# Will this change to a Trainium2 kernel pass its check?

The kernel runs 3 model parts in a row (starcoder3, gmlpb, pe) on the 8 cores of one Trainium2 chip. It is written with Tile and Bass and kept as a source tree under src/, which a build step joins into one file. The check builds it, runs it in the instruction-level simulator with the race detector on, and compares the outputs with a reference. The source before the change passes.

## The change

~~~diff
--- a/src/gmlpb/layer.py
+++ b/src/gmlpb/layer.py
@@ -21,10 +21,10 @@
 def buffers(k, b):
     m = k.mem
     return [m[f"gm_{name}"][:] for name in (f"h{b}0", f"h{b}1", f"allstats{b}", f"zr{b}0", f"zr{b}1")]
-def block(k, b, x, meet, late):
+def block(k, b, x, meet, low, high):
     m = k.mem
     rows.stats(k, b, x)
-    k.rest.fill("gm_norm")
+    k.rest.fill(f"gm_norm{b}")
     rows.turn(k, b, x)
     for half in range(2):
         meet.gather(m[f"gm_h{b}{half}"][:], m[f"gm_h_own{half}"][:], "R q b t -> S q b R t")
@@ -32,21 +32,24 @@
         down.send(k, meet, "low", range(TILES, TILES + 1))
     rows.add_bias(k, b, x)
     positions.constants(k, b)
-    k.rest.fill("gm_h")
+    if b:
+        k.rest.sums(5)
+    k.rest.fill(f"gm_h{b}")
     features.gates(k, b)
     stats, all_ = m["gm_stats"][:].rearrange("p t s -> p (t s)"), m[f"gm_allstats{b}"][:]
     meet.gather(all_.rearrange("p c t s -> p c (t s)"), stats, "R p f -> S p R f")
     if b:
-        late()
+        high.send(meet)
+    else:
+        k.rest.send(meet, range(1))
     features.values(k, b)
     pe_layer.early_loads(k, ("qkv", "o")[b], f"gm_allstats{b}")
-    if b == 0:
-        down.last_low_rows(k, 3)
-        late()
     if b:
         enter.tables(k)
         k.rest.fill("gm_stats1")
     else:
+        down.last_low_rows(k, 3)
+        low.send(meet)
         for half in range(2):
             positions.transpose(k, 1, half)
             k.rest.fill(f"gm_stats0{half}")
@@ -54,15 +57,18 @@
     features.mix(k, b)
     features.send(k, b, meet)
     k.rest.fill(f"gm_parts{b}")
+    if b == 0:
+        k.sends.hold(["gm_zr01"])
+        k.rest.send(meet, range(1, 2))
 def run(k):
     rows_ = lambda t: k.mem["sc_y0" if t < TILES else "sc_y0_last"][16 * t : 16 * t + 16, :]
-    low = Output(k, "y0_low", rows_, 512, k.outs[0][:, 0:512], range(TILES + 1))
-    outs = buffers(k, 0) + buffers(k, 1) + [k.mem[f"sc_low_recv{TILES}"][:]] + k.rest.buffers(range(2)) + [low.all[:]]
-    with meeting(k, outs, n=len(outs) - 1, phases=2, roots=1) as meet:
-        block(k, 0, lambda: k.mem["sc_y0"][0:ROWS, :], meet, lambda: low.send(meet))
+    low, high = Output(k, "y0_low", rows_, 512, k.outs[0][:, 0:512], range(TILES + 1)), k.rest.output(range(2))
+    outs = buffers(k, 0) + buffers(k, 1) + [k.mem[f"sc_low_recv{TILES}"][:]] + k.rest.buffers(range(2))
+    with meeting(k, outs + [low.all[:], high.all[:]], phases=2, roots=2) as meet:
+        block(k, 0, lambda: k.mem["sc_y0"][0:ROWS, :], meet, low, high)
         meet.phase_over()
         pe_layer.early_loads(k, "tables", "gm_zr01")
         rows.collect(k, 0, "gm_x")
-        block(k, 1, lambda: k.mem["gm_x"][:], meet, lambda: k.rest.send(meet, range(2)))
-    return low
+        block(k, 1, lambda: k.mem["gm_x"][:], meet, low, high)
+    return [low, high]
 
--- a/src/pe/attend.py
+++ b/src/pe/attend.py
@@ -33,10 +33,10 @@
         if i == 2:
             scaled.append(scale(k, 0))
         t, one = divmod(i - HEADS - 2, HEADS)
-        if extra and i >= 7:
+        if extra:
             others = [lambda mixed, work=extra.pop(0): work(banks)]
         else:
-            others = [lambda mixed: idle(k, (5, 4, 3, 3, 2)[min(i, 4)], banks)]
+            others = [lambda mixed: idle(k, 3 if i < 4 else 2, banks)]
         return ([lambda mixed: project(t, one, mixed)] if 0 <= t < TILES else []) + others
     def mixed_out(t):
         return m["pe_mix"][:, P * t : P * t + P], k.bank(OUT)[:, 0:P]
--- a/src/pe/layer.py
+++ b/src/pe/layer.py
@@ -11,8 +11,9 @@
     k.stream.hold([behind])
     k.stream.send([{"tables": loads.tables, "qkv": loads.w_qkv, "o": lambda k: loads.weights(k, "o")}[name](k)])
 def late_loads(k):
+    k.stream.hold(["pe_h1"])
     k.stream.send([loads.repeated(k, "pe_scales", ("ls_a", "ls_m")), loads.repeated(k, "pe_bias", ("b_o", "b_down"))])
-    k.stream.send([loads.weights(k, "down"), loads.weights(k, "up")])
+    k.stream.send([loads.weights(k, "up")] + loads.w_down(k))
 def send_parts(k, meet, pieces):
     for t, j in pieces:
         meet.scatter_rows((k.mem[f"pe_recv{t}{j}"][:], k.mem[f"pe_part{t}{j}"][:]))
@@ -25,33 +26,31 @@
     halves = [m[f"pe_out{j}"] for j in range(COLS)]
     y2 = LastOutput(k, halves, lambda t, cols: m[f"pe_y{cols.start // 512}"][16 * t : 16 * t + 16, :], k.outs[2], range(TILES))
     recv = [m[f"pe_recv{t}{j}"][:] for t in range(TILES) for j in range(COLS)]
-    high = [k.rest.output(range(2))] + [k.rest.output(range(t, t + 1)) for t in range(2, 5)]
+    high = [k.rest.output(range(t, t + 1)) for t in range(2, 5)]
     roots = [one.all[:] for one in (y1, *high)] + [half[:] for half in halves]
     outs = [m[f"pe_h{i}"][:] for i in range(2)] + recv + [m[f"pe_h2{i}"][:] for i in range(2)] + roots
     n = len(outs) + len(recv) + 2
     rows.collect(k, 1, "gm_y")
-    with meeting(k, outs + k.rest.buffers(range(2, 5)), n=n, phases=2, roots=len(roots)) as meet:
+    with meeting(k, outs + k.rest.buffers(range(2, 5)), n=n, phases=3, roots=len(roots)) as meet:
         k.rest.fill("pe_norm")
         enter.stats(k)
         enter.norm(k)
         gather(k, meet, "pe_h")
         k.rest.send(meet, range(2, 4))
+        meet.phase_over()
         y1.send(meet)
         k.rest.fill("pe_h")
         late_loads(k)
-        k.rest.sums(5)
         for one in (*before, y1):
             one.write()
         qkv.run(k)
         table(k, ACT.Exp)
+        attend.run(k, k.rest.pieces(3))
         k.rest.send(meet, range(4, 5))
+        send_parts(k, meet, [(t, j) for t in range(TILES) for j in range(COLS)])
+        k.rest.sums(5)
+        k.sends.hold([f"pe_recv{TILES - 1}{COLS - 1}"])
         high[0].send(meet)
-        attend.run(k, k.rest.pieces(3))
-        send_parts(k, meet, [(t, j) for t in range(TILES) for j in range(COLS)])
-        k.rest.sums(2)
-        k.sends.hold([f"pe_recv{TILES - 1}{COLS - 1}"])
-        high[1].send(meet)
-        high[0].write()
         owned.base(k, 0, lambda cols: m["gm_y"][0:48, :])
         warm(k, 6, "pe_parts")
         with section(k, "pe_mid"):
@@ -67,11 +66,11 @@
         meet.phase_over()
         with section(k, "pe_scale"):
             owned.scale(k, 1)
-        for one in high[2:]:
+        for one in high[1:]:
             one.send(meet)
         owned.base(k, 1, lambda cols: m["pe_x4"][:, cols])
         warm(k, 18, "pe_h2")
-        for one in high[1:]:
+        for one in high:
             one.write()
         with section(k, "pe_mlp"):
             banks, parts = Ring([0, 1, 2, 3]), Parts(k, Ring([4, 5, 6, 7]))
--- a/src/pe/loads.py
+++ b/src/pe/loads.py
@@ -13,6 +13,10 @@
     return "pe_wqkv", [(out[:, :, P * i : P * i + P], tiles(k.ins[f"pe_w_{name}"])) for i, name in enumerate("qkv")]
 def weights(k, name):
     return f"pe_w{name}", [(k.mem[f"pe_w{name}"][:], tiles(k.ins[f"pe_w_{name}"]))]
+def w_down(k):
+    w, half = tiles(k.ins["pe_w_down"]), [k.mem[f"pe_wdown{i}"] for i in range(2)]
+    n = half[0].shape[1]
+    return [(f"pe_wdown{i}", [(half[i][:], w[:, n * i : n * i + n, :])]) for i in range(2)]
 def tables(k):
     out = k.mem["pe_rot_raw"]
     return "pe_rot_raw", [(out[:, i], k.ins["pe_" + n].rearrange("(i p) d -> p i d", p=P)) for i, n in enumerate(("cos", "sin"))]
--- a/src/pe/mlp.py
+++ b/src/pe/mlp.py
@@ -22,6 +22,6 @@
     for j in range(COLS):
         for t in range(TILES):
             cols = slice(512 * j, 512 * j + 512)
-            pairs = [(m["pe_hid"][:, b, P * t : P * t + P], m["pe_wdown"][:, b, cols]) for b in range(UP_BLOCKS)]
+            pairs = [(m["pe_hid"][:, b, P * t : P * t + P], m[f"pe_wdown{b // 2}"][:, b % 2, cols]) for b in range(UP_BLOCKS)]
             parts.group(f"pe_part{t}{j}", m[f"pe_part{t}{j}"][:], pairs, ready)
 
--- a/src/pe/owned.py
+++ b/src/pe/owned.py
@@ -14,9 +14,10 @@
             cols = slice(512 * j, 512 * j + 512)
             k.DVE.mark(k.dve.tensor_tensor(m["pe_x4"][:, cols], before(cols), m["pe_bias"][:, which, cols], OP.add))
 def scale(k, which):
-    w = k.mem[("pe_wo", "pe_wdown")[which]]
-    for b in range(w.shape[1]):
-        point = k.DVE.mark(k.dve.tensor_tensor(w[:, b, :], w[:, b, :], k.mem["pe_scales"][:, which, :], OP.mult))
+    for name in (["pe_wo"], ["pe_wdown0", "pe_wdown1"])[which]:
+        w = k.mem[name]
+        for b in range(w.shape[1]):
+            point = k.DVE.mark(k.dve.tensor_tensor(w[:, b, :], w[:, b, :], k.mem["pe_scales"][:, which, :], OP.mult))
     return point
 def collect_piece(k, j, out, banks):
     m, bank, cols = k.mem, banks.take(k.PE), slice(512 * j, 512 * j + 512)
--- a/src/pe/plan.py
+++ b/src/pe/plan.py
@@ -1,14 +1,15 @@
 from src.common.kern import BF16, F32
 from src.pe.config import COLS, HALF, KT, ROWS, TILES, TOKENS, UP_BLOCKS, WIDTH
-from src.starcoder3.plan import RA, RB, RC, RD, RE, RF, SLOT
+from src.starcoder3.plan import RA, RB, RC, RD, SLOT
 def place(k, places):
     at, s = k.mem.place, places["att"]
     at("pe_wqkv", [128, KT, 384], BF16, RC, ("gm_1", "pe_in"))
     at("pe_wo", [128, 1, WIDTH], BF16, RC + 2 * SLOT, ("gm_1", "pe_att"))
-    at("pe_wup", [128, KT, 512], BF16, RE + 8192, ("pe_in", "pe_mlp"))
-    at("pe_wdown", [128, UP_BLOCKS, WIDTH], BF16, RF, ("pe_in", "pe_mlp"))
-    at("pe_scales", [128, 2, WIDTH], BF16, RF + 8192, ("pe_att", "pe_mlp"))
-    at("pe_bias", [ROWS, 2, WIDTH], BF16, RF + 12288, ("pe_att", "pe_mlp"))
+    at("pe_wup", [128, KT, 512], BF16, RD + 27648, ("pe_in", "pe_mlp"))
+    for i in range(2):
+        at(f"pe_wdown{i}", [128, UP_BLOCKS // 2, WIDTH], BF16, RB + 2 * i * SLOT + 1024, ("pe_in", "pe_mlp"))
+    at("pe_scales", [128, 2, WIDTH], BF16, RC + 3 * SLOT + 1024, ("pe_in", "pe_mlp"))
+    at("pe_bias", [ROWS, 2, WIDTH], BF16, RC + SLOT + 1024, ("pe_in", "pe_mlp"))
     at("pe_rot_raw", [128, 2, TILES, 32], BF16, RC + 2 * SLOT + 4096, ("gm_1", "pe_in"))
     at("pe_rot_wide", [128, 2, TILES, 128], BF16, RC + 2 * SLOT + 4480, ("gm_1", "pe_in"))
     at("pe_cos", [128, TOKENS], BF16, RC + 4 * SLOT, ("gm_1", "pe_in"))
@@ -35,10 +36,10 @@
             at(f"pe_part{t}{j}", [128, 512], BF16, RA + 12800 + 2048 * t + 1024 * j, ("pe_att", "pe_mlp"))
             at(f"pe_recv{t}{j}", [128, 512], BF16, RA + 18944 + 2048 * t + 1024 * j, ("pe_in", "pe_mlp"))
     at("pe_x4", [ROWS, WIDTH], F32, RA + 25088, ("pe_mid", "pe_mlp"))
-    at("pe_n2", [ROWS, WIDTH], BF16, RD + 29696, ("pe_mid", "pe_mid"))
+    at("pe_n2", [ROWS, WIDTH], BF16, RA, ("pe_mid", "pe_mid"))
     at("pe_hid", [128, UP_BLOCKS, TOKENS], BF16, places["mix"] + 768, ("pe_mlp", "pe_mlp"))
     for j in range(COLS):
-        at(f"pe_y{j}", [ROWS, 512], BF16, RD + 31744 + 1024 * j, ("pe_mlp", "end"))
+        at(f"pe_y{j}", [ROWS, 512], BF16, RA + 2048 + 1024 * j, ("pe_mlp", "end"))
         at(f"pe_out{j}", [128, TILES, 512], BF16, RB + SLOT + 3072 * j, ("pe_in", "end"))
     assert COLS == 2
 
--- a/src/schedule.py
+++ b/src/schedule.py
@@ -16,8 +16,8 @@
     k.sends = Stream(k, "pool", k.pool, 0)
     with k.tc.manual_schedule():
         program(k)
-GAPS = {"low0": 1, "low1": 1, "gm_norm": 2, "gm_h": 3, "gm_stats00": 1, "gm_stats01": 1, "gm_stats1": 2}
-GAPS |= {"gm_parts0": 2, "gm_parts1": 2, "pe_norm": 2, "pe_h": 3}
+GAPS = {"low0": 1, "low1": 1, "gm_norm0": 2, "gm_h0": 3, "gm_stats00": 1, "gm_stats01": 1, "gm_parts0": 2}
+GAPS |= {"gm_norm1": 2, "gm_h1": 1, "gm_stats1": 2, "gm_parts1": 2, "pe_norm": 2, "pe_h": 2}
 def program(k):
     k.rest = Rest(k, GAPS)
     setup.identity(k)
@@ -25,6 +25,5 @@
     layer.queries(k)
     layer.attention(k)
     layer.mlp(k)
-    low = gm_layer.run(k)
-    pe_layer.run(k, [low])
+    pe_layer.run(k, gm_layer.run(k))
 
--- a/src/starcoder3/plan.py
+++ b/src/starcoder3/plan.py
@@ -30,7 +30,7 @@
         at(f"sc_recv{t}", [128, WIDTH], BF16, RC + SLOT * t, ("sc_att", "sc_collectA"))
         at(f"sc_low_part{t}", [128, 512], BF16, RB + SLOT * t, ("sc_upB", "gm_0"))
         at(f"sc_low_recv{t}", [128, 512], BF16, RC + SLOT * t, ("sc_upA", "gm_0"))
-        at(f"sc_high_part{t}", [128, 512 * (COLS - 1)], BF16, RB + SLOT * t + 1024, ("gm_0", "gm_1" if t < 2 else "pe_in"))
+        at(f"sc_high_part{t}", [128, 512 * (COLS - 1)], BF16, RB + SLOT * t + 1024, ("gm_0", "gm_1" if t < 3 else "pe_att"))
         at(f"sc_high_recv{t}", [128, 512 * (COLS - 1)], BF16, RD + 5120 * t, ("gm_0" if t < 2 else "pe_in", "end"))
     at("sc_affine", [128, 4, KT], F32, places["end"] + 2560, ("start", "sc_upA"))
     at("vec_rows1", [128, 128], BF16, places["end"] + 2944, ("start", "sc_upA"))
@@ -49,7 +49,7 @@
     for b in range(UP_BLOCKS):
         base, first = (RE, "sc_att") if b < 3 else (RF, "sc_upA")
         at(f"sc_wdlow{b}", [128, 512], BF16, base + SLOT * (b % 3), (first, "gm_0"))
-        at(f"sc_wdhigh{b}", [128, WIDTH - 512], BF16, base + SLOT * (b % 3) + 1024, (first, "gm_1"))
+        at(f"sc_wdhigh{b}", [128, WIDTH - 512], BF16, base + SLOT * (b % 3) + 1024, (first, "pe_att"))
 def first_norm(at):
     at("sc_x_0", [ROWS, WIDTH // 2], BF16, RC, ("start", "sc_ln1"))
     at("sc_x_1", [ROWS, WIDTH // 2], BF16, RB + 4 * SLOT, ("start", "sc_ln1"))
--- a/src/starcoder3/rest.py
+++ b/src/starcoder3/rest.py
@@ -35,9 +35,13 @@
             banks.over(k)
         self.summed = steps.stop
     def pieces(self, n):
-        steps = range(self.summed, self.summed + n)
-        self.summed = steps.stop
-        return [lambda banks, i=i: down.high_rows(self.k, (A, B)[i // PIECES], 1 + i % PIECES, banks) for i in steps]
+        groups, parts = range(self.made, self.made + n), []
+        self.made = groups.stop
+        def piece(banks, g):
+            if not parts:
+                parts.append(Parts(self.k, banks, ("act",)))
+            down.group(self.k, parts[0], g // PIECES, 1 + g % PIECES)
+        return [lambda banks, g=g: piece(banks, g) for g in groups]
     def output(self, tiles):
         k = self.k
         chunk = A if tiles.start < B.first else B
~~~

## Review

No result has been printed yet; the change moves several tiles and splits output rounds between phases. The question for this listing is which files src/ contains and where the memory placement, streams and meetings are likely defined.

~~~text
$ wc -l src/*
     1 src/NAME
   206 src/build.py
    41 src/common/arena.py
    68 src/common/attention.py
    11 src/common/collect.py
    28 src/common/consts.py
    55 src/common/exchange.py
    29 src/common/flip.py
    53 src/common/kern.py
    24 src/common/norm_rows.py
    49 src/common/order.py
    25 src/common/parts.py
    23 src/common/root.py
    26 src/common/rope.py
    11 src/common/rows.py
    58 src/common/setup.py
    11 src/common/softmax.py
    22 src/common/stream.py
    30 src/common/vectors.py
    35 src/common/weave.py
     7 src/gmlpb/config.py
    80 src/gmlpb/features.py
    67 src/gmlpb/layer.py
    38 src/gmlpb/loads.py
    40 src/gmlpb/plan.py
    37 src/gmlpb/positions.py
    30 src/gmlpb/rows.py
     7 src/main.py
    51 src/pe/attend.py
     9 src/pe/config.py
    33 src/pe/enter.py
    88 src/pe/layer.py
    18 src/pe/loads.py
    26 src/pe/mlp.py
    44 src/pe/owned.py
    43 src/pe/plan.py
    47 src/pe/qkv.py
    29 src/schedule.py
    19 src/shards.py
     3 src/stages.py
    63 src/starcoder3/attend.py
    24 src/starcoder3/config.py
    40 src/starcoder3/down.py
    35 src/starcoder3/kv.py
   133 src/starcoder3/layer.py
    59 src/starcoder3/ln1.py
    41 src/starcoder3/loads.py
    84 src/starcoder3/plan.py
    70 src/starcoder3/q.py
    38 src/starcoder3/residual.py
    48 src/starcoder3/rest.py
    23 src/starcoder3/up.py
  2180 total
~~~

The listing shows 2180 lines, with src/starcoder3/plan.py, src/pe/plan.py, src/common/arena.py, src/common/exchange.py and src/common/stream.py among them. The question here is which tiles src/starcoder3/plan.py places, at which offsets and for which sections.

~~~text
$ cat -n src/starcoder3/plan.py | sed -n '1,80p'
1	from src.common.kern import BF16, F32
2	from src.starcoder3.config import A, B, CHUNKS, COLS, HEADS, KT, P, PIECE, PIECES, ROWS, TILES, TOKENS, UP_BLOCKS, WIDTH
3	SLOT = 6144
4	RA, RB, RC, RD, RE, RF, S = 0, 31232, 61952, 92672, 129536, 147968, 166400
5	def place(k, s):
6	    at = k.mem.place
7	    weights(at)
8	    first_norm(at)
9	    for i, c in enumerate(CHUNKS):
10	        at(f"sc_x1{c.name}", [c.rows, WIDTH], BF16, s + 6144 * i, ("start", "end"))
11	    s += 12288
12	    at("sc_bias_kv", [4, P], BF16, s, ("start", "sc_kv"))
13	    places = {"bias0": s, "att": s + 4096, "mix": s + 16640, "h2own": s + 20480, "end": s + 24320}
14	    attention(at, places)
15	    for g in range(PIECES):
16	        at(f"sc_h2A_own{g}", [128, PIECE, A.rows], BF16, places["bias0"] + 2048 + 384 * g, ("sc_collectA", "sc_upA"))
17	        own = (places["h2own"] + 2560, places["end"] + 3200)[g // 2] + 576 * (g % 2)
18	        at(f"sc_h2B_own{g}", [128, PIECE, B.rows], BF16, own, ("sc_collectA", "sc_upA"))
19	        at(f"sc_h2A{g}", [128, 8, PIECE, A.rows], BF16, RA + 3200 * g, ("sc_collectA", "sc_upA"))
20	        at(f"sc_h2B{g}", [128, 8, PIECE, B.rows], BF16, RA + 12800 + 4608 * g, ("sc_collectA", "sc_upB"))
21	        at(f"sc_n2A{g}", [A.rows, P * PIECE], BF16, RB + 1536 * g, ("sc_collectA", "sc_collectA"))
22	        at(f"sc_n2B{g}", [B.rows, P * PIECE], BF16, RB + SLOT + 1536 * g, ("sc_collectA", "sc_upA"))
23	    at("sc_temp2", [128, PIECE * B.rows], F32, places["att"] + 11392, ("sc_collectA", "sc_upA"))
24	    for b in range(UP_BLOCKS):
25	        at(f"sc_hidA{b}", [128, 256], BF16, places["att"] + 512 * b, ("sc_upA", "gm_1"))
26	        at(f"sc_hidB{b}", [128, 384], BF16, places["att"] + 3072 + 768 * b, ("sc_upA", "pe_in"))
27	    for t in range(TILES):
28	        part = ("sc_collectA" if t == 4 else "sc_att", "sc_att" if t < 2 else "sc_collectA")
29	        at(f"sc_part{t}", [128, WIDTH], BF16, RB + SLOT * t, part)
30	        at(f"sc_recv{t}", [128, WIDTH], BF16, RC + SLOT * t, ("sc_att", "sc_collectA"))
31	        at(f"sc_low_part{t}", [128, 512], BF16, RB + SLOT * t, ("sc_upB", "gm_0"))
32	        at(f"sc_low_recv{t}", [128, 512], BF16, RC + SLOT * t, ("sc_upA", "gm_0"))
33	        at(f"sc_high_part{t}", [128, 512 * (COLS - 1)], BF16, RB + SLOT * t + 1024, ("gm_0", "gm_1" if t < 2 else "pe_in"))
34	        at(f"sc_high_recv{t}", [128, 512 * (COLS - 1)], BF16, RD + 5120 * t, ("gm_0" if t < 2 else "pe_in", "end"))
35	    at("sc_affine", [128, 4, KT], F32, places["end"] + 2560, ("start", "sc_upA"))
36	    at("vec_rows1", [128, 128], BF16, places["end"] + 2944, ("start", "sc_upA"))
37	    at("sc_affine_raw", [4 * PIECES, P * PIECE], BF16, RC + 4 * SLOT + 1280, ("start", "sc_ln1"))
38	    at("sc_y0", [16 * (TILES - 1), 512], BF16, places["end"], ("gm_0", "end"))
39	    at("sc_y0_last", [ROWS, 512], BF16, places["mix"] + 2560, ("gm_0", "gm_1"))
40	    return places
41	def weights(at):
42	    for g in range(4):
43	        at(f"sc_wk{g}", [128, 6, 256], BF16, RB + SLOT * g, ("start", "sc_kv"))
44	        at(f"sc_wv{g}", [128, 6, 256], BF16, RB + SLOT * g + 3072, ("start", "sc_kv"))
45	        at(f"sc_wq{g}", [128, 6, 384], BF16, RE + 4608 * g, ("start", "sc_q"))
46	        at(f"sc_wup{g}", [128, 6, 768], BF16, RD + 9216 * g, ("start", "sc_upB"))
47	    for h in range(HEADS):
48	        at(f"sc_wo{h}", [128, WIDTH], BF16, RF + SLOT * h, ("start", "sc_collectA"))
49	    for b in range(UP_BLOCKS):
50	        base, first = (RE, "sc_att") if b < 3 else (RF, "sc_upA")
51	        at(f"sc_wdlow{b}", [128, 512], BF16, base + SLOT * (b % 3), (first, "gm_0"))
52	        at(f"sc_wdhigh{b}", [128, WIDTH - 512], BF16, base + SLOT * (b % 3) + 1024, (first, "gm_1"))
53	def first_norm(at):
54	    at("sc_x_0", [ROWS, WIDTH // 2], BF16, RC, ("start", "sc_ln1"))
55	    at("sc_x_1", [ROWS, WIDTH // 2], BF16, RB + 4 * SLOT, ("start", "sc_ln1"))
56	    at("sc_temp1", [128, PIECE * B.rows], F32, RC + 4 * SLOT + 3072, ("start", "sc_ln1"))
57	    at("sc_n", [ROWS, WIDTH], BF16, RC + SLOT, ("start", "sc_ln1"))
58	    own = RC + 2 * SLOT
59	    for g in range(PIECES):
60	        at(f"sc_h1A_own{g}", [128, PIECE, A.rows], BF16, own + 384 * g, ("start", "sc_kv"))
61	        at(f"sc_h1B_own{g}", [128, PIECE, B.rows], BF16, own + 1536 + 576 * g, ("start", "sc_kv"))
62	        at(f"sc_h1A{g}", [128, 8, PIECE, A.rows], BF16, RA + 3200 * g, ("start", "sc_q"))
63	        at(f"sc_h1B{g}", [128, 8, PIECE, B.rows], BF16, RA + 12800 + 4608 * g, ("start", "sc_att"))
64	    at("sc_v_own", [128, 2, ROWS], BF16, RC + 2 * SLOT + 3840, ("start", "sc_kv"))
65	    at("sc_k_dup", [128, 8, ROWS], BF16, RC + 2 * SLOT + 4352, ("start", "sc_kv"))
66	    at("sc_v_dup", [ROWS, 8, 128], BF16, RC + 3 * SLOT, ("start", "sc_kv"))
67	    at("sc_rot_raw", [128, 2, TILES, 64], BF16, RC + 3 * SLOT + 2048, ("start", "sc_ln1"))
68	    at("vec_rows0", [128, 128], BF16, RC + 3 * SLOT + 4608, ("start", "sc_q"))
69	def attention(at, places):
70	    s = places["att"]
71	    at("sc_q", [128, HEADS, TOKENS], BF16, s, ("sc_q", "sc_att"))
72	    at("sc_kT", [128, TOKENS], BF16, s + 3840, ("sc_q", "sc_att"))
73	    at("sc_v", [128, TILES, 128], BF16, s + 5120, ("sc_kv", "sc_att"))
74	    for i in range(3):
75	        at(f"sc_p{i}", [128, 512], BF16, s + 6400 + 1024 * i, ("sc_att", "sc_att"))
76	        at(f"sc_pT{i}", [128, 512], BF16, s + 9472 + 1024 * i, ("sc_att", "sc_att"))
77	    for i in range(3):
78	        at(f"sc_raw{i}", [128, 384], BF16, RB + 4 * SLOT + 768 * i, ("sc_q", "sc_att"))
79	    for i in range(4):
80	        at(f"sc_turn{i}", [128, 384], BF16, RB + 4 * SLOT + 2304 + 768 * i, ("sc_q", "sc_att"))
~~~

The listing shows src/starcoder3/rest.py with 48 lines, which the change edits in pieces. The question here is how fill, sums, send, output and pieces keep their counters and which steps each call covers.

~~~text
$ cat -n src/starcoder3/rest.py | sed -n '1,48p'
1	from src.common.arena import BANKS
2	from src.common.order import Ring, section
3	from src.common.parts import Parts
4	from src.common.root import Output
5	from src.starcoder3 import down
6	from src.starcoder3.config import A, B, COLS, TILES
7	PIECES = COLS - 1
8	class Rest:
9	    def __init__(self, k, gaps):
10	        self.k, self.gaps, self.made, self.sent, self.summed, self.turn = k, gaps, 0, 0, 0, 0
11	    def fill(self, gap):
12	        k, groups = self.k, range(self.made, min(self.made + self.gaps[gap], PIECES * TILES))
13	        if not groups:
14	            return
15	        self.turn += 1
16	        with section(k, f"sc_rest{self.turn}"):
17	            parts = Parts(k, Ring(BANKS["rest"]), ("act",))
18	            for g in groups:
19	                down.group(k, parts, g // PIECES, 1 + g % PIECES)
20	            parts.banks.over(k)
21	        self.made = groups.stop
22	    def buffers(self, tiles):
23	        return [self.k.mem[f"sc_high_recv{t}"][:] for t in tiles]
24	    def send(self, meet, tiles):
25	        assert tiles.stop * PIECES <= self.made
26	        down.send(self.k, meet, "high", tiles)
27	        self.sent = tiles.stop
28	    def sums(self, n):
29	        k, steps = self.k, range(self.summed, self.summed + n)
30	        assert self.sent >= (A.n if steps.stop <= PIECES else TILES)
31	        with section(k, f"sc_sums{self.summed}"):
32	            banks = Ring(BANKS["rest"])
33	            for i in steps:
34	                down.high_rows(k, (A, B)[i // PIECES], 1 + i % PIECES, banks)
35	            banks.over(k)
36	        self.summed = steps.stop
37	    def pieces(self, n):
38	        steps = range(self.summed, self.summed + n)
39	        self.summed = steps.stop
40	        return [lambda banks, i=i: down.high_rows(self.k, (A, B)[i // PIECES], 1 + i % PIECES, banks) for i in steps]
41	    def output(self, tiles):
42	        k = self.k
43	        chunk = A if tiles.start < B.first else B
44	        def rows(t):
45	            first = 16 * (t - chunk.first)
46	            return k.mem[f"sc_x1{chunk.name}"][first : first + 16, 512:]
47	        out = k.outs[0][128 * tiles.start : 128 * tiles.stop, 512:]
48	        return Output(k, f"y0_high{tiles.start}", rows, 512 * PIECES, out, tiles)
~~~

src/starcoder3/rest.py answers the counter question: made and summed only advance, and sends assert tiles.stop times PIECES against made. The placement file gives section ranges per tile. The question here is how src/common/arena.py turns those section ranges into allocations and checks overlap.

~~~text
$ cat -n src/common/arena.py | sed -n '1,41p'
1	import math
2	from concourse import mybir
3	from src.stages import WHEN
4	SLAB = 207 * 1024
5	BANKS = {
6	    "scores": (0, 1),
7	    "turned": (2, 3),
8	    "mixed": 4,
9	    "beside": (5, 6, 7),
10	    "first_norm": (0, 1, 2, 3),
11	    "queries": (2, 3, 4, 5, 6, 7),
12	    "turn_a": (1, 2, 3),
13	    "hidden": (0, 1, 2, 3, 4, 5),
14	    "sums_b": (6, 7),
15	    "turn_b": (0, 1, 6, 7),
16	    "low": (4, 5, 6),
17	    "rest": (6, 7),
18	}
19	class Placed:
20	    def __init__(self, name, handle, touch):
21	        self.name, self.handle, self.touch, self.shape = name, handle, touch, handle.shape
22	    def __getitem__(self, key):
23	        self.touch(self.name, self.handle)
24	        return self.handle[key]
25	class Arena:
26	    def __init__(self, nc, touch):
27	        self.nc, self.touch = nc, touch
28	        self.base = -(-nc.sbuf_base // 32) * 32
29	        nc.alloc_sbuf_tensor("arena", [128, SLAB], mybir.dt.uint8)
30	        self.placed, self.tensors = [], {}
31	    def place(self, name, shape, dtype, offset, life):
32	        size, life = math.prod(shape[1:]) * mybir.dt.size(dtype), (WHEN[life[0]], WHEN[life[1]])
33	        assert offset % 32 == 0 and offset + size <= SLAB, (name, offset, size)
34	        for other, at, length, lives in self.placed:
35	            apart = at + length <= offset or offset + size <= at or lives[1] < life[0] or life[1] < lives[0]
36	            assert apart, f"{name} {offset, size, life} meets {other} {at, length, lives}"
37	        self.placed.append((name, offset, size, life))
38	        handle = self.nc.alloc_sbuf_tensor_at(name, list(shape), dtype, offset=self.base + offset)
39	        self.tensors[name] = Placed(name, handle, self.touch)
40	    def __getitem__(self, name):
41	        return self.tensors[name]
~~~

src/starcoder3/plan.py places sc_high_part and sc_wdhigh with section pairs that the change alters. The question here is how meetings, gathers, scatters, phases and roots are counted in src/common/exchange.py.

~~~text
$ cat -n src/common/exchange.py | sed -n '1,55p'
1	from contextlib import contextmanager
2	from concourse import bass, mybir
3	from concourse.libnrt import PhysicalAddress, get_dma_mask_from_physical, logical_to_physical_core_id
4	from src.common.kern import CORES, EVERYONE
5	class Meeting:
6	    def __init__(self, k, cc, n, phases, roots):
7	        self.k, self.cc, self.turn, self.sources = k, cc, 0, []
8	        self.locals, self.root_locals = list(cc.sems[n : n + phases]), list(cc.sems[n + phases : n + phases + roots])
9	        self.local = self.locals.pop(0) if phases else None
10	    def to_root(self, out, pieces):
11	        sem, local = self.cc.sems[self.turn], self.root_locals.pop(0) if self.root_locals else None
12	        self.turn += 1
13	        for arm in self.k.tc.SwitchCoreId([mybir.EngineType.Pool]):
14	            rank = arm.logical % CORES
15	            places = [logical_to_physical_core_id(arm.logical - rank + r, arm.node_id_4) for r in range(CORES)]
16	            root = PhysicalAddress.from_phys(places[0], node_id=arm.node_id_4)
17	            masks = [get_dma_mask_from_physical(place, places[0]) for place in places]
18	            moves = []
19	            for piece, rows in pieces:
20	                moves.append(([bass.Src(rows)], [bass.Dst(piece(rank), rid=root.rid, pnc=root.pnc, write_sem=sem.sem)]))
21	            self.cc.remote_dma_fused([bass.RemoteDMATransfer(dma_engine_mask=masks[rank], pieces=moves)], local_sem=local)
22	            if local:
23	                self.cc.wait_inc(local, bin(masks[rank]).count("1"), acquire_for_writing=[rows for _, rows in pieces])
24	            if rank == 0:
25	                self.cc.wait_inc(sem, sum(bin(mask).count("1") for mask in masks), acquire=[out])
26	    def exchange(self, out, mine, source=None, **pattern):
27	        self.exchanges([(out, mine, source)], **pattern)
28	    def exchanges(self, triples, **pattern):
29	        sem, total = self.cc.sems[self.turn], 0
30	        self.turn += 1
31	        for out, mine, source in triples:
32	            total += self.cc.remote_dma_broadcast_einops(out, mine, remote_sem=sem, local_sem=self.local, **pattern)
33	            self.sources.append(mine if source is None else source)
34	        self.cc.wait_inc(sem, total, acquire=[out for out, _, _ in triples])
35	    def phase_over(self):
36	        if self.local and self.sources:
37	            n = len(self.sources) * self.k.nc.gpsimd.remote_dma_broadcast_local_sem_inc
38	            self.cc.wait_inc(self.local, n, acquire_for_writing=self.sources)
39	        self.local, self.sources = self.locals.pop(0) if self.locals else None, []
40	    def gather(self, out, mine, pattern):
41	        self.exchange(out, mine, repeat=pattern)
42	    def scatter(self, out, mine, pattern, source=None):
43	        self.exchange(out, mine, source, rearrange=pattern)
44	    def gather_turned(self, all_, own):
45	        self.gather(all_.rearrange("q c b t -> q c (b t)"), own[:].rearrange("q b t -> q (b t)"), "R q f -> S q R f")
46	    def scatter_rows(self, *pairs):
47	        self.exchanges([(received, parts, None) for received, parts in pairs], rearrange="R (S p) f -> S (R p) f")
48	@contextmanager
49	def meeting(k, outs, stream=None, n=None, phases=0, roots=0):
50	    n = n or len(outs)
51	    with k.tc.collective(replica_groups=EVERYONE, shared_outs=outs, sems=n + phases + roots, stream=stream) as cc:
52	        one = Meeting(k, cc, n, phases, roots)
53	        yield one
54	        assert one.turn == n and not one.root_locals, "a semaphore of the meeting is not used"
55	        one.phase_over()
~~~

The change adds k.sends.hold and k.stream.hold calls, while the listing shows src/common/stream.py with 22 lines. The question here is what hold waits for and how send issues the transfers.

~~~text
$ cat -n src/common/stream.py | sed -n '1,22p'
1	class Stream:
2	    def __init__(self, k, name, engine, depth):
3	        self.k, self.name, self.engine, self.turn = k, name, engine, 0
4	        self.held = k.tc.alloc_semaphore(f"{name}_held")
5	        self.ring = [k.tc.alloc_semaphore(f"{name}{i}") for i in range(depth)]
6	    def hold(self, names):
7	        done = {}
8	        with self.k.tc.tile_critical(name=f"{self.name}_hold{self.turn}", done=done):
9	            tensors = [self.k.mem[x][:] for x in names]
10	            self.engine.keepalive_nop([self.engine.lower_ap(x) for x in tensors])
11	            self.engine.nop().then_inc(self.held, 1)
12	            done[(self.held, 1)] = tensors
13	    def send(self, loads, **how):
14	        assert len(loads) <= len(self.ring)
15	        done = {}
16	        with self.k.tc.tile_critical(name=f"{self.name}_{self.turn}", done=done):
17	            for name, dmas, *sources in loads:
18	                sem = self.ring[self.turn % len(self.ring)]
19	                self.turn += 1
20	                for out, in_ in dmas:
21	                    self.engine.dma_start(out=out, in_=in_, **how).then_inc(sem, 16)
22	                done[(sem, 16 * len(dmas))] = [self.k.mem[x][:] for x in (name, *sources)]
~~~

src/common/exchange.py shows that phase_over names the sources of the exchanges in acquire_for_writing (to_root does so for the rows it sends), and stream loads declare named tiles in done. The question here is which tiles in src/pe/plan.py, by their offsets, share bytes with the moved pe_wup, pe_wdown, pe_scales, pe_bias, pe_n2 and pe_y tiles.

~~~text
$ cat -n src/pe/plan.py | sed -n '1,43p'
1	from src.common.kern import BF16, F32
2	from src.pe.config import COLS, HALF, KT, ROWS, TILES, TOKENS, UP_BLOCKS, WIDTH
3	from src.starcoder3.plan import RA, RB, RC, RD, RE, RF, SLOT
4	def place(k, places):
5	    at, s = k.mem.place, places["att"]
6	    at("pe_wqkv", [128, KT, 384], BF16, RC, ("gm_1", "pe_in"))
7	    at("pe_wo", [128, 1, WIDTH], BF16, RC + 2 * SLOT, ("gm_1", "pe_att"))
8	    at("pe_wup", [128, KT, 512], BF16, RE + 8192, ("pe_in", "pe_mlp"))
9	    at("pe_wdown", [128, UP_BLOCKS, WIDTH], BF16, RF, ("pe_in", "pe_mlp"))
10	    at("pe_scales", [128, 2, WIDTH], BF16, RF + 8192, ("pe_att", "pe_mlp"))
11	    at("pe_bias", [ROWS, 2, WIDTH], BF16, RF + 12288, ("pe_att", "pe_mlp"))
12	    at("pe_rot_raw", [128, 2, TILES, 32], BF16, RC + 2 * SLOT + 4096, ("gm_1", "pe_in"))
13	    at("pe_rot_wide", [128, 2, TILES, 128], BF16, RC + 2 * SLOT + 4480, ("gm_1", "pe_in"))
14	    at("pe_cos", [128, TOKENS], BF16, RC + 4 * SLOT, ("gm_1", "pe_in"))
15	    at("pe_sin", [128, TOKENS], BF16, RC + 4 * SLOT + 1024, ("gm_1", "pe_in"))
16	    at("pe_n", [ROWS, 512], BF16, places["h2own"], ("pe_in", "pe_in"))
17	    for i in range(2):
18	        at(f"pe_h_own{i}", [128, HALF, ROWS], BF16, places["h2own"] + 1024 + 384 * i, ("pe_in", "pe_in"))
19	        at(f"pe_h2_own{i}", [128, HALF, ROWS], BF16, places["h2own"] + 1792 + 384 * i, ("pe_mid", "pe_mid"))
20	        at(f"pe_h{i}", [128, 8, HALF, ROWS], BF16, RA + 3072 * i, ("pe_in", "pe_in"))
21	        at(f"pe_h2{i}", [128, 8, HALF, ROWS], BF16, RA + 6144 + 3072 * i, ("pe_in", "pe_mlp"))
22	    at("pe_q", [128, TOKENS], BF16, s, ("pe_in", "pe_att"))
23	    at("pe_k", [128, TOKENS], BF16, s + 768, ("pe_in", "pe_att"))
24	    at("pe_v", [128, TILES, 128], BF16, s + 1536, ("pe_in", "pe_att"))
25	    for i in range(3):
26	        at(f"pe_raw{i}", [128, TOKENS], BF16, s + 7680 + 768 * i, ("pe_in", "pe_in"))
27	        at(f"pe_p{i}", [128, TOKENS], BF16, s + 7680 + 768 * i, ("pe_att", "pe_att"))
28	        at(f"pe_pT{i}", [128, TOKENS], BF16, s + 9984 + 768 * i, ("pe_att", "pe_att"))
29	    for i in range(4):
30	        turn = s + 9984 + 768 * i if i < 3 else places["mix"] + 768
31	        at(f"pe_turn{i}", [128, TOKENS], BF16, turn, ("pe_in", "pe_in"))
32	    at("pe_mix", [128, TOKENS], BF16, places["mix"], ("pe_att", "pe_att"))
33	    for t in range(TILES):
34	        for j in range(COLS):
35	            at(f"pe_part{t}{j}", [128, 512], BF16, RA + 12800 + 2048 * t + 1024 * j, ("pe_att", "pe_mlp"))
36	            at(f"pe_recv{t}{j}", [128, 512], BF16, RA + 18944 + 2048 * t + 1024 * j, ("pe_in", "pe_mlp"))
37	    at("pe_x4", [ROWS, WIDTH], F32, RA + 25088, ("pe_mid", "pe_mlp"))
38	    at("pe_n2", [ROWS, WIDTH], BF16, RD + 29696, ("pe_mid", "pe_mid"))
39	    at("pe_hid", [128, UP_BLOCKS, TOKENS], BF16, places["mix"] + 768, ("pe_mlp", "pe_mlp"))
40	    for j in range(COLS):
41	        at(f"pe_y{j}", [ROWS, 512], BF16, RD + 31744 + 1024 * j, ("pe_mlp", "end"))
42	        at(f"pe_out{j}", [128, TILES, 512], BF16, RB + SLOT + 3072 * j, ("pe_in", "end"))
43	    assert COLS == 2
~~~

src/starcoder3/rest.py calls down.group, down.high_rows and down.send, whose bodies are not yet printed. The question here is which tiles those three in src/starcoder3/down.py read and write, and how many turns a send takes.

~~~text
$ cat -n src/starcoder3/down.py | sed -n '1,40p'
1	from src.common.collect import add_parts, picker, shifted
2	from src.common.kern import OP
3	from src.common.order import section
4	from src.starcoder3.config import A, B, CHUNKS, COLS, P, ROWS, TILES, UP_BLOCKS
5	def group(k, parts, t, j):
6	    m, chunk = k.mem, A if t < B.first else B
7	    at, part, cols = P * (t - chunk.first), "high" if j else "low", slice(512 * max(0, j - 1), 512 * max(1, j))
8	    pairs = [(m[f"sc_hid{chunk.name}{b}"][:, at : at + P], m[f"sc_wd{part}{b}"][:, cols]) for b in range(UP_BLOCKS)]
9	    if j == 0:
10	        parts.group(f"sc_low_part{t}", m[f"sc_low_part{t}"][:], pairs)
11	    else:
12	        parts.group(f"sc_high_part{t}", m[f"sc_high_part{t}"][:, 512 * (j - 1) : 512 * j], pairs)
13	def send(k, meet, which, tiles):
14	    pairs = [(k.mem[f"sc_{which}_recv{t}"][:], k.mem[f"sc_{which}_part{t}"][:]) for t in tiles]
15	    for some in [[pair] for pair in pairs] if which == "low" else [pairs]:
16	        meet.scatter_rows(*some)
17	def low_rows(k, bank):
18	    m, cols, rows = k.mem, slice(0, 512), 16 * (TILES - 1)
19	    received = [m[f"sc_low_recv{t}"][:] for t in range(TILES - 1)]
20	    residual = [(shifted(k, c.rows, 16 * c.first, rows), m[f"sc_x1{c.name}"][:, cols]) for c in CHUNKS]
21	    psum, summed = add_parts(k, bank, received, rows, residual)
22	    k.DVE.wait(summed)
23	    return k.DVE.mark(k.dve.tensor_copy(m["sc_y0"][:], psum))
24	def last_low_rows(k, bank):
25	    m, first = k.mem, 16 * (TILES - 1)
26	    with section(k, "sc_low_last"):
27	        psum, w = k.bank(bank)[0:ROWS, :], shifted(k, B.rows, 16 * B.first, ROWS)
28	        k.pe.matmul(psum, picker(k, TILES - 1, ROWS), m[f"sc_low_recv{TILES - 1}"][:], start=True, stop=False)
29	        k.DVE.wait(k.PE.mark(k.pe.matmul(psum, w, m["sc_x1B"][:, 0:512], start=False, stop=True)))
30	        k.DVE.mark(k.dve.tensor_copy(m["sc_y0_last"][first:ROWS, :], psum[first:ROWS, :]))
31	def high_rows(k, chunk, j, banks):
32	    m, rows, cols, bank = k.mem, chunk.rows, slice(512 * j, 512 * j + 512), banks.take(k.PE)
33	    x1 = m[f"sc_x1{chunk.name}"]
34	    received = [m[f"sc_high_recv{t}"][:, 512 * (j - 1) : 512 * j] for t in chunk.tiles]
35	    psum, summed = add_parts(k, bank, received, rows, [])
36	    k.DVE.wait(summed)
37	    point = k.DVE.mark(k.dve.tensor_tensor(x1[:, cols], psum, x1[:, cols], OP.add))
38	    banks.free(point)
39	    return point
40	assert COLS == 6
~~~

The gm meeting gains early rest sends and tiles in src/gmlpb/plan.py may share bytes with moved tiles. The question here is which offsets and lifetimes src/gmlpb/plan.py gives.

~~~text
$ cat -n src/gmlpb/plan.py | sed -n '1,40p'
1	from src.common.kern import BF16, F32
2	from src.gmlpb.config import CORES, KT, OWN, P, ROWS, TILES, WIDE
3	from src.starcoder3.plan import RA, RB, RC, RD, SLOT
4	def place(k, places):
5	    at, end = k.mem.place, places["end"]
6	    for b in range(2):
7	        last = f"gm_{b}"
8	        slot, wide, small = RC + SLOT * b + 1024, RC + SLOT * (2 + b) + 1024, RC + SLOT * 4 + 1024
9	        at(f"gm_wg{b}", [128, KT, OWN], BF16, slot, ("sc_upA", last))
10	        at(f"gm_wv{b}", [128, KT, WIDE], BF16, slot + 1536, ("sc_upA", last))
11	        at(f"gm_wouta{b}", [128, CORES, 512], BF16, RD + (10240, 27648)[b], ("gm_0", last))
12	        at(f"gm_woutb{b}", [128, CORES // 2, 512], BF16, RD + (18432, 22528)[b], ("gm_0", last))
13	        at(f"gm_wposT{b}", [128, TILES, 512], BF16, wide, ("sc_upA", last))
14	        at(f"gm_c{b}1", [128, 512], BF16, wide + 4096, ("sc_upA", last))
15	        at(f"gm_c{b}0", [128, 512], BF16, small + 1024 * b, ("sc_upA", last))
16	        at(f"gm_wpos{b}", [128, TILES, 512], BF16, RB + SLOT * (3 + b) + 1024, ("sc_upA", "sc_upB"))
17	        at(f"gm_bpos{b}", [P, 512], BF16, RB + SLOT * (3 + b) + 5120, ("sc_upA", "sc_upB"))
18	    for b in range(2):
19	        at(f"gm_bg{b}", [1, OWN], BF16, end + 1024 + 384 * b, ("start", "gm_1"))
20	        at(f"gm_bo{b}", [ROWS, 512], BF16, places["bias0"] + 1024 * b, ("sc_upA", "gm_1"))
21	        at(f"gm_wperm{b}", [128, TILES, 512], BF16, RB + SLOT * (0 if b == 0 else 2) + 1024, ("sc_upA", "sc_upB"))
22	        at(f"gm_bp{b}", [P, 512], BF16, small + 2048 + 1024 * b, ("sc_upA", "gm_1"))
23	    low, high = RA, RA + 12800
24	    for half in range(2):
25	        at(f"gm_h0{half}", [128, KT // 2, 8, ROWS], BF16, low + 2048 * half, ("gm_0", "gm_1"))
26	        at(f"gm_h1{half}", [128, KT // 2, 8, ROWS], BF16, high + 7680 + 2048 * half, ("gm_0", "gm_1"))
27	        at(f"gm_h_own{half}", [128, KT // 2, ROWS], BF16, high + 3072 + 256 * half, ("gm_0", "gm_1"))
28	        at(f"gm_n{half}", [128, 2, WIDE], BF16, low + 5632 + 1024 * half, ("gm_0", "gm_1"))
29	        at(f"gm_u{half}", [128, 512], BF16, low + 7680 + 1024 * half, ("gm_0", "gm_1"))
30	        at(f"gm_z{half}", [128, 512], BF16, low + 9728 + 1024 * half, ("gm_0", "gm_1"))
31	    at("gm_v", [128, TILES, OWN], BF16, low + 4096, ("gm_0", "gm_1"))
32	    at("gm_stats", [128, TILES, 6], F32, low + 11776, ("gm_0", "gm_1"))
33	    for b in range(2):
34	        at(f"gm_allstats{b}", [128, 8, TILES, 6], F32, (low + 11872, high + 3584)[b], ("gm_0", "gm_1"))
35	        at(f"gm_zr{b}0", [128, CORES, ROWS], BF16, high + 4608 + 1024 * b, ("gm_0", "gm_1"))
36	        at(f"gm_zr{b}1", [128, CORES + 1, ROWS], BF16, high + (11776, 13824)[b], ("gm_0", "gm_1"))
37	    at("gm_x", [ROWS, 512], F32, high, ("gm_0", "gm_1"))
38	    at("gm_rows_n", [ROWS, 512], BF16, high + 2048, ("gm_0", "gm_1"))
39	    at("gm_y", [ROWS, 512], BF16, high + 16384, ("gm_1", "end"))
40	    at("turn_temp", [128, KT * ROWS], F32, high + 17408, ("gm_0", "end"))
~~~

The plan lines show that the moved tiles avoid byte overlap by section, so open hazards include: three loads in one stream send against the ring depth, sc_high_part2 read by DMA while pe_wdown1 loads, and rest fills. The question here is where streams, fills and pe_wdown are used in src/.

~~~text
$ grep -rnE 'Stream\(|rest\.|pe_wdown|k\.stream|k\.sends|sc_high|GAPS|meeting\(|place\(' src
src/starcoder3/down.py:12:        parts.group(f"sc_high_part{t}", m[f"sc_high_part{t}"][:, 512 * (j - 1) : 512 * j], pairs)
src/starcoder3/down.py:34:    received = [m[f"sc_high_recv{t}"][:, 512 * (j - 1) : 512 * j] for t in chunk.tiles]
src/starcoder3/layer.py:17:    k.stream.send(loads.rows(k))
src/starcoder3/layer.py:19:    k.stream.send([load for g in range(4) for load in loads.w_kv(k, g)], max_dma_last_dim=1536)
src/starcoder3/layer.py:20:    k.stream.send([loads.w_q(k, g) for g in range(4)], max_dma_last_dim=2304)
src/starcoder3/layer.py:24:    k.stream.send([(name, dmas)] + gm_loads.biases(k))
src/starcoder3/layer.py:28:    with meeting(k, outs, phases=1) as meet:
src/starcoder3/layer.py:41:    k.stream.hold([f"sc_h1B{PIECES - 1}"])
src/starcoder3/layer.py:42:    k.stream.send([loads.w_o(k, h) for h in range(3)] + loads.residual(k))
src/starcoder3/layer.py:43:    k.stream.send([loads.w_up(k, g) for g in range(2)])
src/starcoder3/layer.py:52:    with meeting(k, outs, n=len(outs) + 1, phases=3) as meet:
src/starcoder3/layer.py:58:        k.stream.hold(["sc_recv1"])
src/starcoder3/layer.py:59:        k.stream.send([loads.w_up(k, 2)])
src/starcoder3/layer.py:77:        k.stream.hold([f"sc_h2A{PIECES - 1}"])
src/starcoder3/layer.py:78:        k.stream.send([loads.w_up(k, 3)])
src/starcoder3/layer.py:82:        k.stream.hold([f"sc_recv{TILES - 1}"])
src/starcoder3/layer.py:83:        k.stream.send([loads.w_down(k, b, "low") for b in range(UP_BLOCKS)] + [gm_loads.positions(k, b) for b in range(2)])
src/starcoder3/layer.py:84:        k.stream.send([loads.w_down(k, UP_BLOCKS - 1, "high")])
src/starcoder3/layer.py:94:    k.stream.hold(["sc_h2B0"])
src/starcoder3/layer.py:95:    k.stream.send(gm_loads.late_biases(k))
src/starcoder3/layer.py:96:    k.stream.send([loads.w_down(k, b, "high") for b in range(UP_BLOCKS - 1)])
src/starcoder3/layer.py:97:    k.stream.send(gm_loads.w_in(k, 0) + gm_loads.w_in(k, 1))
src/starcoder3/layer.py:115:    with meeting(k, [m[f"sc_low_recv{t}"][:] for t in range(TILES - 1)], phases=1) as meet:
src/starcoder3/layer.py:127:        k.rest.fill("low0")
src/starcoder3/layer.py:131:        k.rest.fill("low1")
src/starcoder3/plan.py:5:def place(k, s):
src/starcoder3/plan.py:33:        at(f"sc_high_part{t}", [128, 512 * (COLS - 1)], BF16, RB + SLOT * t + 1024, ("gm_0", "gm_1" if t < 2 else "pe_in"))
src/starcoder3/plan.py:34:        at(f"sc_high_recv{t}", [128, 512 * (COLS - 1)], BF16, RD + 5120 * t, ("gm_0" if t < 2 else "pe_in", "end"))
src/starcoder3/rest.py:23:        return [self.k.mem[f"sc_high_recv{t}"][:] for t in tiles]
src/pe/owned.py:17:    w = k.mem[("pe_wo", "pe_wdown")[which]]
src/pe/layer.py:11:    k.stream.hold([behind])
src/pe/layer.py:12:    k.stream.send([{"tables": loads.tables, "qkv": loads.w_qkv, "o": lambda k: loads.weights(k, "o")}[name](k)])
src/pe/layer.py:14:    k.stream.send([loads.repeated(k, "pe_scales", ("ls_a", "ls_m")), loads.repeated(k, "pe_bias", ("b_o", "b_down"))])
src/pe/layer.py:15:    k.stream.send([loads.weights(k, "down"), loads.weights(k, "up")])
src/pe/layer.py:28:    high = [k.rest.output(range(2))] + [k.rest.output(range(t, t + 1)) for t in range(2, 5)]
src/pe/layer.py:33:    with meeting(k, outs + k.rest.buffers(range(2, 5)), n=n, phases=2, roots=len(roots)) as meet:
src/pe/layer.py:34:        k.rest.fill("pe_norm")
src/pe/layer.py:38:        k.rest.send(meet, range(2, 4))
src/pe/layer.py:40:        k.rest.fill("pe_h")
src/pe/layer.py:42:        k.rest.sums(5)
(75 lines in all)
~~~

The grep in src/ shows a stream send in src/starcoder3/layer.py line 20 with four loads, so three loads in a send fit the ring. The question here is where docs/ speaks of done, overlapping addresses and critical sections.

~~~text
$ grep -rnE 'tile_critical|done=|alloc_sbuf_tensor_at|overlap' docs
(library or docs, not printed)
~~~

The docs grep pointed to docs/trainium-docs/programming-models/02-tile.md. The question here is how Tile orders aliased tensors and critical sections.

~~~text
$ cat -n docs/trainium-docs/programming-models/02-tile.md | sed -n '134,172p'
(library or docs, not printed)
~~~

src/common/stream.py line 8 names a hold by a turn that k.sends.send would advance, and k.sends has depth 0, so the name shared by two k.sends holds stays open. The question here is whether the changed kernel passes the check.

## Verdict

1. The change sends high tiles 0 and 1 in gm block 0, sums A in block 1, moves the last three groups into pe_att, and moves the late weights.
2. Bytes: pe_wdown1 shares bytes with sc_high_part2, which is sent after pe_h. Its placement life ends at gm_1, but the new phase_over names the parts of tiles 2 and 3 as sources ahead of late_loads, so the load likely waits. Part 0 is released by block 0's phase_over. pe_wup takes RD+27648, where gm_wouta1 ends at gm_1. pe_n2 and pe_y lie over pe_h0 and pe_h1, which end at pe_in.
3. sc_hidB is read in pe_att although its life ends at pe_in; src/pe/plan.py places no pe_att tile in att+3072 to att+7680.
4. Groups: 2+5+2+2 = 11 by gm_parts0, covering two tiles; +7 = 18 by gm_parts1; +2 = 20 before tiles 2 and 3; +2+3 = 25 before tile 4.
5. Counts: the gm meeting gains one output (high.all) and two turns; the last meeting loses one root and one turn. Three phases match two phase_over calls and the exit.
6. Open: both k.sends holds likely carry the section name pool_hold0, and no line shows a refusal. This weighs little; the outcome is likely a pass.

Forecast: passes.

## The check

~~~text
tile_stack_starcoder3_gmlpb_pe.py: 50 modules, 2039 lines
Relative error of output 0 in the simulator: 5.286e-03
Relative error of output 1 in the simulator: 7.751e-03
Relative error of output 2 in the simulator: 8.249e-03
1 passed
~~~

## What the pass rests on

The check passed with relative errors of 5.286e-03, 7.751e-03 and 8.249e-03, so the shared name pool_hold0 is not refused. Which failure, if any, appears when the phase_over after the send of tiles 2 and 3 in src/pe/layer.py is taken away and phases goes back to 2?

The added phase_over names sc_high_part2 and sc_high_part3 as sources whose local slot must count their sends as done before the bytes may be rewritten. src/pe/plan.py places pe_wdown1 at RB+2*SLOT+1024, where sc_high_part2 starts. Without that phase_over the sources are named at the later one after pe_h2, behind late_loads. For a send that is given local_sem=, Tile itself does not follow when it ends (TileCollectiveContext in lib/concourse/tile.py), and the hold on pe_h1 covers the gather and not this send, so the load should race with the send's read of sc_high_part2.

~~~diff
--- a/src/pe/layer.py
+++ b/src/pe/layer.py
@@ -31,13 +31,12 @@
     outs = [m[f"pe_h{i}"][:] for i in range(2)] + recv + [m[f"pe_h2{i}"][:] for i in range(2)] + roots
     n = len(outs) + len(recv) + 2
     rows.collect(k, 1, "gm_y")
-    with meeting(k, outs + k.rest.buffers(range(2, 5)), n=n, phases=3, roots=len(roots)) as meet:
+    with meeting(k, outs + k.rest.buffers(range(2, 5)), n=n, phases=2, roots=len(roots)) as meet:
         k.rest.fill("pe_norm")
         enter.stats(k)
         enter.norm(k)
         gather(k, meet, "pe_h")
         k.rest.send(meet, range(2, 4))
-        meet.phase_over()
         y1.send(meet)
         k.rest.fill("pe_h")
         late_loads(k)
~~~

The build likely succeeds and the run likely stops with a RaceCondition between the SP load that writes pe_wdown1 and the remote send that reads sc_high_part2 on the same bytes.

~~~text
tile_stack_starcoder3_gmlpb_pe.py: 50 modules, 2038 lines
E   concourse.bass_interp.WorkerRaceCondition: Worker process crashed during simulation: 1 (exit code 1), 2 (exit code 1), 3 (exit code 1), 4 (exit code 1), 5 (exit code 1), 6 (exit code 1), 7 (exit code 1), 8 (exit code 1)
E   Worker 1 raised bass_rust.RaceCondition: Single-core race (core 0)
E   WRITE(timed_kernel/pe_wdown1_320) without proper synchronization with prior op READ(timed_kernel/sc_high_part2_247) that updates collective_29_88 to 48, but this WRITE only waited on collective_29_88 >= 0. The prior op reads the source of core 0's remote-DMA group 52: 1 of 8 directions arrived; core 0 semaphore 126: arrival value 76, this WRITE is ordered after 48 (semaphore values counted in increments since the start of the program). The current op is SDMA packets on HWDGE queue of SP (qSPDynamicHW) engines 0,1,2,3,4,5,6,7,8,9,10,11,12,13,14,15 (#98 on engine 0).
E   Prior Instruction I-5685 :  PL RemoteDMABroadcastHostgenTriggerAnt wait:S[act_line]>=114 out=[dt.bfloat16@timed_kernel/sc_high_recv2_248_set:[[2560, 128], [1, 2560]]] in=[dt.bfloat16@timed_kernel/sc_high_part2_247_set:[[2560, 128], [1, 2560]]] contiguous_bytes=5120 remote_sem=126 remote_sem_name=collective_7_88 local_sem_update=SyncUpdate(sync_type='semaphore', id=148, ant_name='collective_29_88', update_mode='sem-add-imm', update_value=16, update_reg=None) src_stride_d=4194304 src_stride_i=262144 src_stride_j=0 dst_stride_s=4194304 dst_stride_i=262144 dst_stride_j=0 dim_i=16 dim_j=1 dst_shared=False cce=0 cce_dtype=0 replica_group_size=8 port_peer_only=False  layer=timed_kernel
E   Current Instruction I-6815 :  SP DMACopy wait:S[DMAHOSTGEN0_88]>=32 out=[dt.bfloat16@timed_kernel/pe_wdown1_320_set:[[2048, 128], [1024, 2], [1, 1024]]] in=[dt.bfloat16@pe_w_down_set+262144:[[1024, 128], [131072, 2], [1, 1024]]] queue=qSPDynamicHW mode=Copy oob_is_err=True cce_op=AluOpType.bypass single_packet=False ant_dge_precooked=True  update:S[sp3]+=16 layer=timed_kernel
E   Prior READ AP: PhysicalAccessPattern(ap=[[2560, 16], [1, 2560]], offset=0, dtype=dt.bfloat16, dynamic_ap_info=None, memref='timed_kernel/sc_high_part2_247', memsetref='timed_kernel/sc_high_part2_247_set', shape_register=None, bass_ap=None)
E   Current WRITE AP: PhysicalAccessPattern(ap=[[2048, 128], [1024, 2], [1, 1024]], offset=0, dtype=dt.bfloat16, dynamic_ap_info=None, memref='timed_kernel/pe_wdown1_320', memsetref='timed_kernel/pe_wdown1_320_set', shape_register=None, bass_ap=None)
E   Shadow view of prior READ:2021
E   Shadow view of current WRITE:2093
E   Prior Instruction Traceback:
E     File "test_sim_stack_starcoder3_gmlpb_pe.py", line 1161, in test_tile_stack_starcoder3_gmlpb_pe
E       _rtest()
E     File "test_sim_stack_starcoder3_gmlpb_pe.py", line 867, in test_tile_stack_starcoder3_gmlpb_pe
E       _ret = tile_stack_starcoder3_gmlpb_pe_kernel(tc, ins, outs)
E     File "src/main.py:7, in tile_stack_starcoder3_gmlpb_pe_kernel
E       schedule__run(common_kern__Kern(tc, ins, outs))
E     File "src/schedule.py:18, in schedule__run
E       schedule__program(k)
E     File "src/schedule.py:28, in schedule__program
E       pe_layer__run(k, gmlpb_layer__run(k))
E     File "src/pe/layer.py:39, in pe_layer__run
E       k.rest.send(meet, range(2, 4))
E     File "src/starcoder3/rest.py:26, in send
E       starcoder3_down__send(self.k, meet, "high", tiles)
E     File "src/starcoder3/down.py:16, in starcoder3_down__send
E       meet.scatter_rows(*some)
E     File "src/common/exchange.py:47, in scatter_rows
E       self.exchanges([(received, parts, None) for received, parts in pairs], rearrange="R (S p) f -> S (R p) f")
E     File "src/common/exchange.py:32, in exchanges
E       total += self.cc.remote_dma_broadcast_einops(out, mine, remote_sem=sem, local_sem=self.local, **pattern)
E     File "concourse/tile.py", line 989, in remote_dma_broadcast_einops
E     File "concourse/bass.py", line 830, in remote_dma_broadcast_einops
E   Current Instruction Traceback:
E     File "test_sim_stack_starcoder3_gmlpb_pe.py", line 1161, in test_tile_stack_starcoder3_gmlpb_pe
E       _rtest()
E     File "test_sim_stack_starcoder3_gmlpb_pe.py", line 867, in test_tile_stack_starcoder3_gmlpb_pe
E       _ret = tile_stack_starcoder3_gmlpb_pe_kernel(tc, ins, outs)
E     File "src/main.py:7, in tile_stack_starcoder3_gmlpb_pe_kernel
...
E     File "src/common/stream.py:21, in send
E       self.engine.dma_start(out=out, in_=in_, **how).then_inc(sem, 16)
E   caused by RuntimeError: in instruction I-6815: OpDebugInfo(OpDebugInfoData { op_name: None, tensorizer_id: None, filename: Some("tile_stack_starcoder3_gmlpb_pe.py"), lineno: Some(174), bass_funcname: Some("common_stream__Stream.send"), kernel_name: Some("test_tile_stack_starcoder3_gmlpb_pe:timed_kernel"), 
E   (The other workers' errors are in this exception's `raised`, and on stderr.)
1 failed
~~~

## Why

The change places pe_wdown1 at RB+2*SLOT+1024, where sc_high_part2 begins, and late_loads in src/pe/layer.py fills it after tiles 2 and 3 are sent. The phase_over added right after that send names both parts in acquire_for_writing, ahead of late_loads, and the check passed. With that phase_over and its third phase taken away, the run stopped with RaceCondition: the SP load of pe_wdown1 had waited only on collective_29_88 >= 0, whereas the send reading sc_high_part2 raises it to 48. The hold on pe_h1 was still in place. The runs do not isolate the other moves. Carry away: the load over sc_high_part2 held with a phase_over naming that part between send and load, and raced without it; before the change pe_wdown lay at RF, clear of those bytes.

Read before the verdict: src/starcoder3/plan.py:1-80, src/starcoder3/rest.py:1-48, src/common/arena.py:1-41, src/common/exchange.py:1-55, src/common/stream.py:1-22, src/pe/plan.py:1-43, src/starcoder3/down.py:1-40, src/gmlpb/plan.py:1-40, docs/trainium-docs/programming-models/02-tile.md:134-172.
